# Will this change to a Trainium2 kernel pass its check?

The kernel runs 3 model parts in a row (nomic, lumina, bloom560) on the 8 cores of one Trainium2 chip. It is written with Tile and Bass and kept as a source tree under src/, which a build step joins into one file. The check builds it, runs it in the instruction-level simulator with the race detector on, and compares the outputs with a reference. The source before the change passes.

## The change

~~~diff
--- a/src/bloom/attention.py
+++ b/src/bloom/attention.py
@@ -7,7 +7,7 @@
 def prepare(core):
     t, v = core.t, core.nc.vector
     core.dve.by(v.memset(t["b_Q"][:, :, :], 0.0))
-    core.dve.by(v.memset(t["b_qk"][:, :], 0.0))
+    core.dve.by(v.memset(t["b_qk"][:, :, :, :], 0.0))
     core.dve.by(v.memset(t["b_one"][:, :], 1.0))
     core.dve.by(v.memset(t["b_ones"][:, :], 1.0))
 def loads(core):
@@ -15,16 +15,16 @@
     key = 4 * np.arange(128)[None, :] + np.arange(4)[:, None]
     table = core.nc.inline_tensor((PAST - key).reshape(1, PAST).astype(np.float32))
     after = core.now()
-    core.stream.load("b_alibi", t["b_alibi"][:, :], table[:, :].to_broadcast([32, PAST]), after)
-    for h in range(2):
-        src = core.ins["bloom560_slope"][h:h + 1].unsqueeze(0).to_broadcast([B, 1])
-        core.stream.load("b_slope", t["b_slope"][B * h:B * (h + 1), 0:1], src, after)
+    core.stream.load("b_alibi", t["b_alibi"][:, :], table[:, :].to_broadcast([128, PAST]), after)
+    core.stream.load("b_slope", t["b_slope"][:, :], core.ins["bloom560_slope"].unsqueeze(0).to_broadcast([128, 2]), after)
 def bias(core):
-    t, v = core.t, core.nc.vector
+    t, v, heads = core.t, core.nc.vector, core.c["spread_f32"]
     core.stream.need(v, "b_alibi", "b_slope")
-    stat = t["b_stat"]
-    core.dve.by(v.tensor_scalar_mul(stat[:, SLOPE:SLOPE + 1], t["b_slope"][:, 0:1], -1.0)).wait(v)
-    core.dve.by(v.tensor_scalar_mul(t["b_alibi"][:, :], t["b_alibi"][:, :], stat[:, SLOPE:SLOPE + 1]))
+    slope = t["b_stat"][:, SLOPE:SLOPE + 1]
+    core.dve.by(v.tensor_mul(slope, t["b_slope"][:, 0:1], heads[:, 0:1])).wait(v)
+    core.dve.by(v.scalar_tensor_tensor(slope, t["b_slope"][:, 1:2], heads[:, 64:65], slope, core.alu.mult, core.alu.add)).wait(v)
+    core.dve.by(v.tensor_scalar_mul(slope, slope, -1.0)).wait(v)
+    core.dve.by(v.tensor_scalar_mul(t["b_alibi"][:, :], t["b_alibi"][:, :], slope))
 def scores(core):
     t, v, pe = core.t, core.nc.vector, core.nc.tensor
     core.dve.mark().wait(v)
@@ -33,15 +33,18 @@
     for h in range(2):
         rows = slice(64 * h, 64 * (h + 1))
         core.dve.by(v.tensor_copy(flat[rows, B * h:B * h + 33 * (B - 1) + 1:33], q[rows, :]))
-        ready = core.dve.by(v.tensor_mul(t["b_qk"][rows, B * h:B * (h + 1)], q[rows, :], k[rows, :]))
+        four = lambda view: view[rows, :].unsqueeze(1).to_broadcast([64, 4, B])
+        ready = core.dve.by(v.tensor_mul(t["b_qk"][rows, :, h, :], four(q), four(k)))
     bank, small = core.side.next(), core.side.next()
-    ps = bank.take(pe)[0:32, :]
+    ps = bank.take(pe)
     ready.wait(pe)
     for m in core.kt_ready:
         m.wait(pe)
-    accumulate(core, ps, [(t["b_Q"][:, b, :], t["b_KT"][:, b, :]) for b in range(B)])
-    new = small.take(pe)[0:32, 0:1]
-    done = core.pe.by(accumulate(core, new, [(t["b_qk"][:, :], t["b_one"][:, :])]))
+    for i in range(4):
+        for c in range(4):
+            accumulate(core, ps[32 * c:32 * (c + 1), :], [(t["b_Q"][:, 4 * c + i, :], t["b_KT"][:, 4 * c + i, :])], start=i == 0, stop=i == 3)
+    new = small.take(pe)[:, 0:1]
+    done = core.pe.by(accumulate(core, new, [(t["b_qk"][:, :, :, :].rearrange("p c h b -> p (c h b)"), t["b_one"][:, :])]))
     yield
     stat, sc = t["b_stat"], t["b_scores"]
     done.wait(v)
@@ -56,12 +59,12 @@
     core.dve.by(v.reciprocal(stat[:, INV:INV + 1], stat[:, SUM:SUM + 1])).wait(v)
     core.dve.by(v.tensor_mul(stat[:, NEW:NEW + 1], t["b_P"][:, PAST:PAST + 1], stat[:, INV:INV + 1])).wait(v)
     for i, col in enumerate((INV, NEW)):
-        core.dve.by(v.tensor_scalar_mul(t["b_diag"][:, i, :], core.c["stack16_f32"][0:32, :], stat[:, col:col + 1]))
+        core.dve.by(v.tensor_scalar_mul(t["b_diag"][:, i, :], core.c["pick_f32"], stat[:, col:col + 1]))
     core.p_ready = done
 def mix(core):
     t, v, pe = core.t, core.nc.vector, core.nc.tensor
     bank = core.side.next()
-    ps = half_words(bank.take(pe))[:, 0:128].rearrange("p (j r) -> p j r", r=32)
+    ps = half_words(bank.take(pe))[:, 0:512].rearrange("p (j r) -> p j r", r=128)
     core.p_ready.wait(pe)
     done = core.pe.by(transposes(core, [(ps[:, j, :], t["b_P"][:, 128 * j:128 * (j + 1)]) for j in range(4)]))
     yield
@@ -73,12 +76,13 @@
     core.stream.need(pe, "b_V")
     turned.wait(pe)
     spread = ps[:, 64:64 + 2 * B]
-    accumulate(core, spread, [(core.c["spread_f32"][0:32, :], t["b_diag"][:, :, :].rearrange("p i b -> p (i b)"))])
+    accumulate(core, spread, [(core.c["spread_f32"], t["b_diag"][:, :, :].rearrange("p i b -> p (i b)"))])
     for part in range(4):
         for b in range(4 * part, 4 * part + 4):
             for h in range(2):
+                row = 32 * (b // 4) + B * h + b
                 accumulate(core, ps[64 * h:64 * (h + 1), b:b + 1],
-                           [(t["b_V"][:, b, h, 64 * j:64 * (j + 1)], t["b_PT"][:, j, B * h + b:B * h + b + 1]) for j in range(4)])
+                           [(t["b_V"][:, b, h, 64 * j:64 * (j + 1)], t["b_PT"][:, j, row:row + 1]) for j in range(4)])
         done = core.pe.by(core.last_matmul)
         yield
     done.wait(v)
--- a/src/bloom/out.py
+++ b/src/bloom/out.py
@@ -1,3 +1,4 @@
+from src.common.glu import two_halves
 from src.common.mm import accumulate
 from src.bloom.config import B, D, FT, KD
 from src.bloom.norm import norm
@@ -32,17 +33,11 @@
     bank.give(mark)
     core.hid_ready = core.on_act(t["b_hid"][:, :, :], t["b_pre"][:, :, :], "Gelu_apprx_tanh", (mark,))
 def parts(core, exchange):
-    t, v, pe = core.t, core.nc.vector, core.nc.tensor
+    t, pe = core.t, core.nc.tensor
     core.stream.need(pe, "b_wd")
     core.hid_ready.wait(pe)
-    for j in range(2):
-        cols = slice(512 * j, 512 * (j + 1))
-        bank = core.side.next()
-        ps = bank.take(pe)[0:B, :]
-        done = core.pe.by(accumulate(core, ps, [(t["b_hid"][:, m, :], t["b_wd"][:, m, cols]) for m in range(FT)]))
-        done.wait(v)
-        mark = core.dve.by(v.tensor_copy(t["b_part"][:, cols], ps))
-        bank.give(mark)
+    mark = two_halves(core, core.side.next(), B, [t["b_hid"][:, m, :] for m in range(FT)],
+                      lambda cols: [t["b_wd"][:, m, cols] for m in range(FT)], t["b_part"])
     return exchange.post("b_parts", lambda r: [(to, t["b_parts"][B * r:B * (r + 1), :], t["b_part"][:, :]) for to in range(8)], [mark])
 def total(core, came):
     t, v, pe = core.t, core.nc.vector, core.nc.tensor
--- a/src/bloom/plan.py
+++ b/src/bloom/plan.py
@@ -10,9 +10,9 @@
     Region(core, P_WORK, P_WORK + 6144, (L_FFN, END)).take("b_wqkv", [128, KD, 384], BF16)
     a = Region(core, P_WORK + 9216, S, (L_FFN, END))
     a.take("b_wu", [128, KD, 128 * FT], BF16)
-    a.take("b_scores", [32, PAST + 4], F32)
-    a.take("b_alibi", [32, PAST], F32)
-    a.take("b_P", [32, PAST + 4], BF16)
+    a.take("b_scores", [128, PAST + 4], F32)
+    a.take("b_alibi", [128, PAST], F32)
+    a.take("b_P", [128, PAST + 4], BF16)
     Region(core, F1, WO, (L_FFN, END)).take("b_wd", [128, FT, D], BF16)
     c = Region(core, F2 + 6144 + 3072 + 6528, P, (L_FFN, END))
     c.take("b_wo", [128, KD, 128], BF16)
@@ -31,12 +31,12 @@
     s.take("b_mom", [128, 3, B], F32)
     s.take("b_qkv", [128, 3, B], F32)
     s.take("b_Q", [128, B, 32], BF16)
-    s.take("b_qk", [128, 32], F32)
+    s.take("b_qk", [128, 4, 2, B], F32)
     s.take("b_one", [128, 1], F32)
-    s.take("b_slope", [32, 1], BF16)
-    s.take("b_stat", [32, 8], F32)
-    s.take("b_diag", [32, 2, B], F32)
-    s.take("b_PT", [128, 4, 32], BF16)
+    s.take("b_slope", [128, 2], BF16)
+    s.take("b_stat", [128, 8], F32)
+    s.take("b_diag", [128, 2, B], F32)
+    s.take("b_PT", [128, 4, 128], BF16)
     s.take("b_mix", [128, B], BF16)
     s.take("b_mid", [128, 2, B], F32)
     s.take("b_y", [128, B], F32)
--- a/src/common/attention.py
+++ b/src/common/attention.py
@@ -82,7 +82,9 @@
         self.units, maxima, self.beside = self._plan(order)
         for f in maxima:
             f()
+            self.core.warm(self.product, self.unit // 256)
     def open(self):
+        self.core.warm(self.product, 4)
         self._rows(*self.units[0])
     def run(self):
         units = len(self.units)
@@ -90,7 +92,8 @@
         later = {}
         for u in range(units):
             for kt in range(n):
-                step = kt + LAG if u == 0 else max(kt + LAG, RESUME + kt // 2)
+                resume = RESUME if self.beside[u] else RESUME + 1
+                step = kt + LAG if u == 0 else max(kt + LAG, resume + kt // 2)
                 later.setdefault(u * n + step, []).append((u, kt))
         for u in range(units):
             self.rows_ready.wait(self.core.nc.tensor)
--- a/src/common/consts.py
+++ b/src/common/consts.py
@@ -16,8 +16,8 @@
     stack = {n: (p[:, None] % n == np.arange(n)[None, :]) * 1.0 for n in (16, 32, 64)}
     narrow = dict(ident=np.eye(128), halves=halves, pairs=pairs, heads=(p[:, None] // E == p[None, :] // E) * 1.0,
                   stack32=stack[32], stack64=stack[64], stack16=stack[16])
-    wide = dict(ident=np.eye(128), stack16=stack[16], mean=np.full((128, 128), 1.0 / 1024),
-                spread=(p[:, None] // 16 == p[None, :] // E) * 1.0)
+    wide = dict(ident=np.eye(128), pick=stack[16] * (p[:, None] // 32 == np.arange(16)[None, :] // 4),
+                mean=np.full((128, 128), 1.0 / 1024), spread=(p[:, None] // 16 % 2 == p[None, :] // E) * 1.0)
     return narrow, wide
 def _load(core, region, name, parts):
     table = core.nc.inline_tensor(np.concatenate(list(parts.values()), axis=1).astype(np.float32))
@@ -29,7 +29,7 @@
     for name, a in parts.items():
         core.c[name + suffix] = tile[:, at:at + a.shape[1]]
         at += a.shape[1]
-def load(core, region, epsilons):
+def load(core, region, epsilons, tables):
     v, (narrow, wide) = core.nc.vector, _matrices()
     core.c = {}
     first = {"ident": wide.pop("ident")}
@@ -39,11 +39,12 @@
     core.stream.need(v, "ident_f32")
     core.c["ident"] = ident[:, :]
     core.ident_ready = core.dve.by(v.tensor_copy(ident[:, :], core.c["ident_f32"]))
+    tables()
     staged = _load(core, Region(core, STAGING, STAGING + 2560, (N_PREP, N_PREP)), "const", narrow)
     tile = region.take("const_bf16", list(staged.shape), BF16)
     _name(core, tile, narrow, "")
     _name(core, _load(core, region, "const_f32", wide), wide, "_f32")
-    core.cast = lambda: (core.stream.need(v, "const"), core.dve.by(v.tensor_copy(tile[:, :], staged[:, :])))
+    core.cast = lambda: (core.stream.need(v, "const", "const_f32"), core.stream.need(core.nc.tensor, "const_f32"), core.dve.by(v.tensor_copy(tile[:, :], staged[:, :])))
     eps = region.take("const_eps", [128, len(epsilons)], F32)
     for i, e in enumerate(epsilons):
         core.dve.by(v.memset(eps[:, i:i + 1], e))
--- a/src/common/glu.py
+++ b/src/common/glu.py
@@ -22,6 +22,18 @@
     banks[1].give(mark)
     s.give(mark)
     return mark
+def two_halves(core, bank, rows, lhsT, weights, out):
+    pe, v = core.nc.tensor, core.nc.vector
+    ps = bank.take(pe)
+    halves = [(ps[32 * j:32 * j + rows, :], weights(slice(512 * j, 512 * (j + 1)))) for j in range(2)]
+    for k, a in enumerate(lhsT):
+        for half, w in halves:
+            accumulate(core, half, [(a, w[k])], start=k == 0, stop=k == len(lhsT) - 1)
+    core.pe.by(core.last_matmul).wait(v)
+    for j, (half, _) in enumerate(halves):
+        mark = core.dve.by(v.tensor_copy(out[:, 512 * j:512 * (j + 1)], half))
+    bank.give(mark)
+    return mark
 def copy_out(core, on_act, out, ps, done):
     if on_act:
         return core.on_act(out, ps, "Copy", (done,))
--- a/src/lumina/ffn.py
+++ b/src/lumina/ffn.py
@@ -1,5 +1,5 @@
 from concourse import bass
-from src.common.glu import copy_out, tile
+from src.common.glu import copy_out, tile, two_halves
 from src.common.mm import accumulate
 from src.common.sems import Ring, Slot
 from src.lumina.config import BLOCK, EARLY, FT, KD, NEXT, PAIR
@@ -50,16 +50,12 @@
             units.load(2)
     return mark
 def early(core, exchange, ready):
-    t, pe, v = core.t, core.nc.tensor, core.nc.vector
+    t, pe = core.t, core.nc.tensor
     ready.wait(pe)
     core.stream.need(pe, "l_d0", "l_d1")
-    for j in range(2):
-        cols = slice(512 * j, 512 * (j + 1))
-        bank = core.side.next()
-        ps = bank.take(pe)[0:NEXT, :]
-        pairs = [(t["l_hidb"][:, m, :], core.l_units.view["d", m // 2][:, m % 2, cols]) for m in range(EARLY)]
-        mark = copy_out(core, False, t["l_bpart"][:, cols], ps, core.pe.by(accumulate(core, ps, pairs)))
-        bank.give(mark)
+    units = core.l_units.view
+    mark = two_halves(core, core.side.next(), NEXT, [t["l_hidb"][:, m, :] for m in range(EARLY)],
+                      lambda cols: [units["d", m // 2][:, m % 2, cols] for m in range(EARLY)], t["l_bpart"])
     return exchange.post("l_bparts", lambda r: [(to, t["l_bparts"][NEXT * r:NEXT * (r + 1), :], t["l_bpart"][:, :]) for to in range(8)], [mark])
 PIECES = ((0, 512), (512, 512), (1024, 256), (1280, 256))
 def _down(core, units, which, cols, ps, between):
--- a/src/nomic/inputs.py
+++ b/src/nomic/inputs.py
@@ -19,7 +19,7 @@
     for side, h in enumerate((pid & 1, (pid + 1) & 1)):
         for n, name in enumerate(("nomic_cos", "nomic_sin")):
             tab = core.ins[name]
-            load("tables", t["n_cs"][:, n, 5 * side:5 * side + 4, :], _side(tab[256:, :], h, 4).rearrange("i p c -> p i c"))
+            load("tables", t["n_cs"][:, n, 5 * side:5 * side + 4, :], _side(tab[256:, :], h, 128))
             load("tables", t["n_cs"][:, n, 5 * side + 4, :], _side(tab[0:256, :], h, 1)[0])
 def _projections(core, pid, names):
     w = core.t["n_wqkv"]
--- a/src/nomic/prep.py
+++ b/src/nomic/prep.py
@@ -44,7 +44,8 @@
         at = 4 * BLOCK * (tile // 5)
         out = t["n_tabT"][:, :, at:at + 4 * BLOCK].rearrange("p r (i j) -> p r i j", j=BLOCK)
         if count == 4:
-            pairs = [(out[:, r, :, 0:MAIN], ps.rearrange("p (i r c) -> p r i c", i=4, r=2)[:, r]) for r in range(2)]
+            pairs = [(out[:, r, :, 0:MAIN].rearrange("p i (q j) -> p i q j", j=4),
+                      ps.rearrange("p (j r i q) -> p r i q j", j=4, r=2, i=4)[:, r]) for r in range(2)]
         else:
             pairs = [(out[:, r, :, MAIN:], ps.rearrange("p (r i j) -> p r i j", r=2, i=4)[:, r]) for r in range(2)]
         marks = [_moved(core, n % 2 == 0, o, s, done) for o, s in pairs]
--- a/src/schedule.py
+++ b/src/schedule.py
@@ -35,8 +35,7 @@
 from src.nomic import prep, qkv as n_qkv
 from src.nomic.config import D, MAIN, REST, T, UNIT
 def begin(core, region):
-    consts.load(core, region, (1e-05, 1e-06))
-    n_in.tables(core)
+    consts.load(core, region, (1e-05, 1e-06), lambda: n_in.tables(core))
     n_in.early(core)
     core.params = Params(core, region)
     for name in ("g_a", "b_a", "g_m", "b_m"):
~~~

## Review

The change widens Bloom attention tiles, reorders constant loads, adds warm calls and merges two banks into one in two_halves. The first question is which files the source tree holds and where the memory regions, streams and banks are set.

~~~text
$ wc -l src/*
     1 src/NAME
    94 src/bloom/attention.py
    39 src/bloom/cache.py
    13 src/bloom/config.py
    31 src/bloom/norm.py
    63 src/bloom/out.py
    49 src/bloom/plan.py
    35 src/bloom/qkv.py
   206 src/build.py
    25 src/common/arena.py
   152 src/common/attention.py
    23 src/common/banks.py
    50 src/common/consts.py
    43 src/common/core.py
    83 src/common/exchange.py
    29 src/common/glu.py
     6 src/common/heads.py
     7 src/common/layout.py
    12 src/common/mm.py
    24 src/common/norms.py
    37 src/common/params.py
    88 src/common/rope.py
    36 src/common/sems.py
     1 src/common/stages.py
    21 src/common/stream.py
    20 src/common/topology.py
    31 src/lumina/attention.py
    16 src/lumina/config.py
    88 src/lumina/ffn.py
    25 src/lumina/finish.py
    60 src/lumina/fold.py
    27 src/lumina/handover.py
    31 src/lumina/inputs.py
    27 src/lumina/mod.py
    79 src/lumina/out_proj.py
    76 src/lumina/plan.py
    23 src/lumina/prep.py
    27 src/lumina/qkv.py
     8 src/main.py
    33 src/nomic/attention.py
    16 src/nomic/config.py
    59 src/nomic/ffn.py
    25 src/nomic/finish.py
    47 src/nomic/inputs.py
    64 src/nomic/out_proj.py
    57 src/nomic/plan.py
    51 src/nomic/prep.py
    25 src/nomic/qkv.py
   225 src/schedule.py
  2308 total
~~~

The list gave 2308 lines in 49 files, with src/bloom/plan.py and src/common/arena.py among them. The next question is how src/bloom/plan.py places the widened tiles and at which offsets and stage limits.

~~~text
$ cat -n src/bloom/plan.py | sed -n '1,49p'
1	from src.common.arena import Region
2	from src.common.core import BF16, F32
3	from src.common.layout import F1, F2, KEYS, P, P_WORK, S, WO
4	from src.common.stages import B_ATT, B_FFN, END, L_FFN, L_OUT, L_QKV, N_FIN, N_PREP
5	from src.bloom.config import B, D, FT, KD, PAST
6	def place(core):
7	    Region(core, KEYS, F1, (L_QKV, B_ATT)).take("b_KT", [128, B, PAST], BF16)
8	    Region(core, P, P + 16384, (L_OUT, B_ATT)).take("b_V", [128, B, 2, 256], BF16)
9	    Region(core, WO, F2, (N_FIN, N_FIN)).take("b_K", [128, B, 2, 256], BF16)
10	    Region(core, P_WORK, P_WORK + 6144, (L_FFN, END)).take("b_wqkv", [128, KD, 384], BF16)
11	    a = Region(core, P_WORK + 9216, S, (L_FFN, END))
12	    a.take("b_wu", [128, KD, 128 * FT], BF16)
13	    a.take("b_scores", [32, PAST + 4], F32)
14	    a.take("b_alibi", [32, PAST], F32)
15	    a.take("b_P", [32, PAST + 4], BF16)
16	    Region(core, F1, WO, (L_FFN, END)).take("b_wd", [128, FT, D], BF16)
17	    c = Region(core, F2 + 6144 + 3072 + 6528, P, (L_FFN, END))
18	    c.take("b_wo", [128, KD, 128], BF16)
19	    c.take("b_parts", [128, D], BF16)
20	    s = core.t["spare"]
21	    s.life = (L_FFN, END)
22	    r = core.t["small"]
23	    r.life = (N_PREP, END)
24	    r.take("b_mixes", [128, KD, B], BF16)
25	    r.take("b_ys", [128, KD, B], F32)
26	    s.take("b_xT", [128, KD, B], BF16)
27	    s.take("b_x", [128, KD, B], F32)
28	    s.take("b_c", [128, KD, B], F32)
29	    s.take("b_sq", [128, KD, B], F32)
30	    s.take("b_h", [128, KD, B], BF16)
31	    s.take("b_mom", [128, 3, B], F32)
32	    s.take("b_qkv", [128, 3, B], F32)
33	    s.take("b_Q", [128, B, 32], BF16)
34	    s.take("b_qk", [128, 32], F32)
35	    s.take("b_one", [128, 1], F32)
36	    s.take("b_slope", [32, 1], BF16)
37	    s.take("b_stat", [32, 8], F32)
38	    s.take("b_diag", [32, 2, B], F32)
39	    s.take("b_PT", [128, 4, 32], BF16)
40	    s.take("b_mix", [128, B], BF16)
41	    s.take("b_mid", [128, 2, B], F32)
42	    s.take("b_y", [128, B], F32)
43	    s.take("b_pre", [128, FT, B], F32)
44	    s.take("b_hid", [128, FT, B], BF16)
45	    s.take("b_bias", [1, D], BF16)
46	    s.take("b_ones", [1, B], BF16)
47	    e = Region(core, F2 + 6144, F2 + 15744, (B_FFN, END))
48	    e.take("b_part", [B, D], BF16)
49	    e.take("b_out", [B, D], BF16)
~~~

Lines 7 to 49 of src/bloom/plan.py place b_scores, b_alibi and b_P after b_wu in a region, and b_qk, b_stat and b_PT in the spare region. The next question is how src/common/attention.py orders begin, open, run and the banks it uses.

~~~text
$ cat -n src/common/attention.py | sed -n '1,80p'
1	from functools import partial
2	from concourse import mybir
3	from src.common.banks import BANK
4	from src.common.core import BF16, F32
5	from src.common.mm import accumulate
6	from src.common.sems import Ring, Slot
7	SCALE = 0.125
8	MAXROWS = slice(64, 66)
9	LAG, RESUME = 2, 5
10	def constants(KT, QT, V):
11	    return [(KT[64:128, :, :], 0.0), (QT[64:128, :, :], 0.0), (V[:, :, :, 64:128], 1.0), (KT[MAXROWS, :, :], -1.0)]
12	class Attention:
13	    def __init__(self, core, region, sums_region, queries, unit, keys, rows_on_dve):
14	        self.core, self.queries, self.unit, self.keys = core, queries, unit, keys
15	        self.tiles, self.per_head = keys // 128, queries // unit
16	        self.width = keys // (2 * -(-keys // (2 * BANK)))
17	        self.parts = keys // (2 * self.width)
18	        self.rows_on_dve = rows_on_dve
19	        qt = queries // 128
20	        self.part = region.take("att_part", [128, qt, 2 * self.parts, 3], F32)
21	        self.top = region.take("att_top", [128, qt, 3], F32)
22	        self.split = region.take("att_split", [128, qt, 2], BF16)
23	        self.scaled = []
24	        self.probs = Ring(Slot(region.take(f"att_p{i}", [128, unit], BF16)) for i in range(7))
25	        self.sums = Slot(sums_region.take("att_sums", [64, unit], F32))
26	    def bind(self, KT, QT, KA, QA, V, dest, wide, narrow, product):
27	        self.KT, self.QT, self.KA, self.QA, self.V, self.dest = KT, QT, KA, QA, V, dest
28	        self.wide, self.narrow, self.product = wide, narrow, product
29	    def _tiles(self, j):
30	        return range(-(-j * self.unit // 128), -(-(j + 1) * self.unit // 128))
31	    def _pair(self, q, p):
32	        at = p * self.width
33	        rows = (slice(0, 64), slice(64, 128))
34	        self._maxima([(self.QA[r, 128 * q:128 * (q + 1)], self.KA[r, at:at + self.width]) for r in rows], self.part[:, q, p, 0:2], "X")
35	    def _single(self, q, p):
36	        keys = [slice((2 * p + b) * self.width, (2 * p + b + 1) * self.width) for b in range(2)]
37	        self._maxima([(self.QT[:, 2, 128 * q:128 * (q + 1)], self.KT[:, 2, k]) for k in keys], self.part[:, q, p, 2:3], "XY")
38	    def _maxima(self, operands, out, axes):
39	        core, v = self.core, self.core.nc.vector
40	        slot = self.wide.next()
41	        pair = slot.take(core.nc.tensor)
42	        for b, (lhsT, rhs) in enumerate(operands):
43	            inst = accumulate(core, pair[:, b, 0:self.width], [(lhsT, rhs)])
44	        core.pe.by(inst).wait(v)
45	        slot.give(core.dve.by(v.tensor_reduce(out, pair[:, :, 0:self.width], getattr(mybir.AxisListType, axes), mybir.AluOpType.max)))
46	    def _rows(self, h, j):
47	        core, v, pe = self.core, self.core.nc.vector, self.core.nc.tensor
48	        first, last = self._tiles(j)[0], self._tiles(j)[-1] + 1
49	        parts = self.parts * (2 if h < 2 else 1)
50	        core.dve.mark().wait(v)
51	        top = self.part[:, first:last, 0, h]
52	        if parts > 1:
53	            top = self.top[:, first:last, h]
54	            view = self.part[:, first:last, 0:parts, h]
55	            core.dve.by(v.tensor_reduce(top, view, mybir.AxisListType.X, mybir.AluOpType.max)).wait(v)
56	        core.dve.by(v.tensor_copy(self.split[:, first:last, 0], top)).wait(v)
57	        ready = core.dve.by(v.tensor_sub(self.split[:, first:last, 1], top, self.split[:, first:last, 0]))
58	        slot = self.wide.next()
59	        pair = slot.take(pe)
60	        ready.wait(pe)
61	        for q in range(first, last):
62	            at = 128 * (q - first)
63	            inst = core.nc.tensor.matmul(pair[0:2, 0, at:at + 128], lhsT=self.split[:, q, :], rhs=core.c["ident"],
64	                                         start=True, stop=True)
65	        done = core.pe.by(inst)
66	        out, in_ = self.QT[MAXROWS, h, 128 * first:128 * last], pair[0:2, 0, 0:128 * (last - first)]
67	        if self.rows_on_dve:
68	            done.wait(v)
69	            mark = core.dve.by(v.tensor_copy(out, in_))
70	        else:
71	            mark = core.on_act(out, in_, "Copy", (done,))
72	        slot.give(mark)
73	        self.rows_ready = mark
74	    def _plan(self, order):
75	        a, b = order
76	        units = [(2, a), (2, b)] + [(h, j) for j in order for h in range(2)]
77	        pairs = {j: [partial(self._pair, q, p) for q in self._tiles(j) for p in range(2 * self.parts)] for j in order}
78	        singles = {j: [partial(self._single, q, p) for q in self._tiles(j) for p in range(self.parts)] for j in order}
79	        third, half = len(pairs[a]) // 4, len(pairs[b]) // 2
80	        return units, singles[a], [singles[b] + pairs[a][:third], pairs[a][third:], pairs[b][:half], pairs[b][half:], [], []]
~~~

Line 24 of src/common/attention.py gives seven probability slots. The next question is what the remaining half of src/common/attention.py does after begin and whether LAG, RESUME and beside bound the step.

~~~text
$ cat -n src/common/attention.py | sed -n '80,152p'
80	        return units, singles[a], [singles[b] + pairs[a][:third], pairs[a][third:], pairs[b][:half], pairs[b][half:], [], []]
81	    def begin(self, order):
82	        self.units, maxima, self.beside = self._plan(order)
83	        for f in maxima:
84	            f()
85	    def open(self):
86	        self._rows(*self.units[0])
87	    def run(self):
88	        units = len(self.units)
89	        exps, n = {}, self.tiles
90	        later = {}
91	        for u in range(units):
92	            for kt in range(n):
93	                step = kt + LAG if u == 0 else max(kt + LAG, RESUME + kt // 2)
94	                later.setdefault(u * n + step, []).append((u, kt))
95	        for u in range(units):
96	            self.rows_ready.wait(self.core.nc.tensor)
97	            at = {}
98	            for i, job in enumerate(self.beside[u]):
99	                at.setdefault(i * (n - 3) // len(self.beside[u]), []).append(job)
100	            for kt in range(n):
101	                self._scores(u, kt, exps)
102	                for pu, pkt in later.get(u * n + kt, []):
103	                    self._product(pu, pkt, exps)
104	                if u and kt == 1:
105	                    self._invert(u - 1)
106	                if u and kt == 2:
107	                    self._scale(u - 1)
108	                for f in at.get(kt, []):
109	                    f()
110	                if u + 1 < units and kt == n - 2:
111	                    self._rows(*self.units[u + 1])
112	        for step in range(units * n, units * n + n):
113	            for pu, pkt in later.get(step, []):
114	                self._product(pu, pkt, exps)
115	        self._invert(units - 1)
116	        self._scale(units - 1)
117	        return self.core.dve.mark()
118	    def _scores(self, u, kt, exps):
119	        core = self.core
120	        h, j = self.units[u]
121	        slot = self.narrow.next()
122	        ps = slot.take(core.nc.tensor)[:, 0:self.unit]
123	        done = core.pe.by(accumulate(core, ps, [(self.KT[:, h, 128 * kt:128 * (kt + 1)], self.QT[:, h, self.unit * j:self.unit * (j + 1)])]))
124	        p = self.probs.next()
125	        p.take(core.nc.scalar)
126	        mark = core.on_act(p.view[:, :], ps, "Exp", (done,), scale=SCALE)
127	        slot.give(mark)
128	        exps[u, kt] = (p, mark)
129	    def _product(self, u, kt, exps):
130	        core, h = self.core, self.units[u][0]
131	        p, mark = exps.pop((u, kt))
132	        if kt == 0:
133	            self.product.take(core.nc.tensor)
134	        mark.wait(core.nc.tensor)
135	        ps = self.product.view[:, 0:self.unit]
136	        inst = core.nc.tensor.matmul(ps, lhsT=self.V[:, kt, h, :], rhs=p.view[:, :], start=kt == 0, stop=kt == self.tiles - 1)
137	        done = core.pe.by(inst)
138	        p.give(done)
139	        self.multiplied = done
140	    def _invert(self, u):
141	        core, w = self.core, self.unit
142	        self.sums.take(core.nc.scalar)
143	        ln = core.on_act(self.sums.view[:, :], self.product.view[64:128, 0:w], "Ln", (self.multiplied,))
144	        self.inverse = core.on_act(self.sums.view[:, :], self.sums.view[:, :], "Exp", (ln,), scale=-1.0)
145	    def _scale(self, u):
146	        core, w, v = self.core, self.unit, self.core.nc.vector
147	        h, j = self.units[u]
148	        self.inverse.wait(v)
149	        mark = core.dve.by(v.tensor_mul(self.dest(h, slice(w * j, w * (j + 1))), self.product.view[0:64, 0:w], self.sums.view[:, :]))
150	        self.product.give(mark)
151	        self.sums.give(mark)
152	        self.scaled.append(mark)
~~~

Line 125 of src/common/attention.py takes a probability slot for the scalar engine. Lines 1 to 49 of src/bloom/plan.py did not show the checks on size. The next question is whether the Region class in src/common/arena.py refuses a region that overflows.

~~~text
$ cat -n src/common/arena.py | sed -n '1,25p'
1	from math import prod
2	from concourse import mybir
3	from src.common.layout import LOW
4	BASE, TOP = LOW, 229368
5	class Arena:
6	    def __init__(self, nc):
7	        assert nc.sbuf_base <= LOW, nc.sbuf_base
8	        self.nc, self.placed, self.tensors = nc, [], []
9	    def place(self, name, shape, dtype, offset, life):
10	        lo, hi = offset, offset + prod(shape[1:]) * mybir.dt.size(dtype)
11	        assert BASE <= lo and hi <= TOP, (name, lo, hi)
12	        first, last = life
13	        for other, lo2, hi2, first2, last2 in self.placed:
14	            assert hi <= lo2 or hi2 <= lo or last < first2 or last2 < first, f"{name} and {other} share bytes and stages"
15	        self.placed.append((name, lo, hi, first, last))
16	        self.tensors.append(self.nc.alloc_sbuf_tensor_at(name, shape, dtype, offset=offset))
17	        return self.tensors[-1]
18	class Region:
19	    def __init__(self, core, lo, hi, life):
20	        self.core, self.at, self.hi, self.life = core, lo, hi, life
21	    def take(self, name, shape, dtype, life=None):
22	        t = self.core.place(name, shape, dtype, self.at, life or self.life)
23	        self.at += -(-prod(shape[1:]) * mybir.dt.size(dtype) // 32) * 32
24	        assert self.at <= self.hi, f"{name} ends at {self.at}, the region at {self.hi}"
25	        return t
~~~

Line 22 of src/common/arena.py places a tile at the region's offset, which line 23 advances by bytes per partition alone, so the row growth from 32 to 128 changes no offset, and line 24 guards a region end. Hazards now named: table order in n_cs, one shared bank in two_halves, seven probability slots. The next question is how src/nomic/inputs.py forms _side.

~~~text
$ cat -n src/nomic/inputs.py | sed -n '1,30p'
1	from concourse import bass
2	from src.common.heads import columns
3	from src.nomic.config import D, MAIN, REST
4	def early(core):
5	    t, load, pid = core.t, core.stream.load, core.pid
6	    sides = (pid & 1, (pid + 1) & 1)
7	    for side, h in enumerate(sides):
8	        mains = _side(core.ins["nomic_x"][256:, :], h, 4).rearrange("i p c -> p i c")
9	        for i in (0, 2):
10	            load(f"x{5 * side + i}", t["n_x_nat"][:, 5 * side + i:5 * side + i + 2, 0:D], mains[:, i:i + 2, :])
11	        load(f"x{5 * side + 4}", t["n_x_nat"][:, 5 * side + 4, 0:D], _side(core.ins["nomic_x"][0:256, :], h, 1)[0])
12	        if side == 0:
13	            _projections(core, pid, ("w_kA", "w_qA"))
14	    _projections(core, pid, ("w_B", "w_v"))
15	def _side(rows, h, tiles):
16	    return rows.rearrange("(two i p) c -> two i p c", two=2, i=tiles)[bass.ds(h, 1)].squeeze(0)
17	def tables(core):
18	    t, load, pid = core.t, core.front.load, core.front_pid
19	    for side, h in enumerate((pid & 1, (pid + 1) & 1)):
20	        for n, name in enumerate(("nomic_cos", "nomic_sin")):
21	            tab = core.ins[name]
22	            load("tables", t["n_cs"][:, n, 5 * side:5 * side + 4, :], _side(tab[256:, :], h, 4).rearrange("i p c -> p i c"))
23	            load("tables", t["n_cs"][:, n, 5 * side + 4, :], _side(tab[0:256, :], h, 1)[0])
24	def _projections(core, pid, names):
25	    w = core.t["n_wqkv"]
26	    pair, single = columns((pid >> 1) & 1)
27	    views = {n: core.ins[f"nomic_w_{n}"].rearrange("(k p) c -> p k c", p=128) for n in "qkv"}
28	    for name, at, source, first, n in (("w_kA", 0, "k", pair, 128), ("w_qA", 128, "q", pair, 128), ("w_B", 256, "q", single, 64),
29	                                       ("w_B", 320, "k", single, 64), ("w_v", 384, "v", pair, 128), ("w_v", 512, "v", single, 64)):
30	        if name in names:
~~~

The next question is how src/nomic/prep.py transposes the table tiles and how the patched copy maps columns.

~~~text
$ cat -n src/nomic/prep.py | sed -n '1,51p'
1	from src.common.banks import half_words
2	from src.common.core import BF16
3	from src.common.mm import transposes
4	from src.nomic.config import BLOCK, D, KD, MAIN, REST
5	def _places(tensor, tile):
6	    side, i = divmod(tile, 5)
7	    at = 4 * BLOCK * side
8	    if i < 4:
9	        return tensor[:, :, at + BLOCK * i:at + BLOCK * i + MAIN]
10	    return tensor[:, :, at:at + 4 * BLOCK].rearrange("p k (i j) -> p k i j", j=BLOCK)[:, :, :, MAIN:]
11	def _moved(core, on_dve, out, in_, done):
12	    if on_dve:
13	        done.wait(core.nc.vector)
14	        return core.dve.by(core.nc.vector.tensor_copy(out, in_))
15	    return core.on_act(out, in_, "Copy", (done,))
16	def tables(core):
17	    v, cs, x = core.nc.vector, core.t["n_cs"], core.t["n_x_nat"]
18	    core.stream.need(v, "tables")
19	    for n in range(2):
20	        out = x[:, :, D + 128 * n:D + 128 * (n + 1)].rearrange("p t (r c) -> p t r c", c=32)
21	        core.dve.by(v.tensor_copy(out, cs[:, n, :, :].unsqueeze(2).to_broadcast([128, 10, 4, 32])))
22	    return core.dve.mark()
23	def turn_x(core, ring, tiles):
24	    t, pe = core.t, core.nc.tensor
25	    for tile in tiles:
26	        core.stream.need(pe, f"x{tile - tile % 5 % 2 if tile % 5 < 4 else tile}")
27	        bank = ring.next()
28	        ps = half_words(bank.take(pe))[:, 0:D].rearrange("p (k c) -> p k c", c=128)
29	        done = core.pe.by(transposes(core, [(ps[:, k, :], t["n_x_nat"][:, tile, 128 * k:128 * (k + 1)]) for k in range(KD)]))
30	        out = _places(t["n_xT"], tile)
31	        src = ps if tile % 5 < 4 else ps.rearrange("p k (i j) -> p k i j", j=REST)
32	        bank.give(_moved(core, tile % 2 == 0, out, src, done))
33	        core.warm(core.banks.slot[4], 2)
34	def turn_tables(core, ring, ready):
35	    t, pe = core.t, core.nc.tensor
36	    ready.wait(pe)
37	    for n, tile in enumerate((0, 5, 4, 9)):
38	        count = 4 if tile % 5 == 0 else 1
39	        bank = ring.next()
40	        ps = half_words(bank.take(pe))[:, 0:256 * count]
41	        moves = [(ps[:, 256 * i + 128 * r:256 * i + 128 * (r + 1)], t["n_x_nat"][:, tile + i, D + 128 * r:D + 128 * (r + 1)])
42	                 for i in range(count) for r in range(2)]
43	        done = core.pe.by(transposes(core, moves))
44	        at = 4 * BLOCK * (tile // 5)
45	        out = t["n_tabT"][:, :, at:at + 4 * BLOCK].rearrange("p r (i j) -> p r i j", j=BLOCK)
46	        if count == 4:
47	            pairs = [(out[:, r, :, 0:MAIN], ps.rearrange("p (i r c) -> p r i c", i=4, r=2)[:, r]) for r in range(2)]
48	        else:
49	            pairs = [(out[:, r, :, MAIN:], ps.rearrange("p (r i j) -> p r i j", r=2, i=4)[:, r]) for r in range(2)]
50	        marks = [_moved(core, n % 2 == 0, o, s, done) for o, s in pairs]
51	        bank.give(marks[-1])
~~~

The lines of src/nomic/prep.py and inputs.py agree: with q = 32i+q', row 4q+t lands in block i of out at place 4q'+t. The next question is in which order the banks that src/bloom/attention.py draws from core.side are taken and given and what reads the widened tiles.

~~~text
$ cat -n src/bloom/attention.py | sed -n '1,80p'
1	import numpy as np
2	from concourse import mybir
3	from src.common.banks import half_words
4	from src.common.mm import accumulate, transposes
5	from src.bloom.config import B, PAST, SCALE
6	TOP, SUM, INV, NEW, SLOPE = range(5)
7	def prepare(core):
8	    t, v = core.t, core.nc.vector
9	    core.dve.by(v.memset(t["b_Q"][:, :, :], 0.0))
10	    core.dve.by(v.memset(t["b_qk"][:, :], 0.0))
11	    core.dve.by(v.memset(t["b_one"][:, :], 1.0))
12	    core.dve.by(v.memset(t["b_ones"][:, :], 1.0))
13	def loads(core):
14	    t = core.t
15	    key = 4 * np.arange(128)[None, :] + np.arange(4)[:, None]
16	    table = core.nc.inline_tensor((PAST - key).reshape(1, PAST).astype(np.float32))
17	    after = core.now()
18	    core.stream.load("b_alibi", t["b_alibi"][:, :], table[:, :].to_broadcast([32, PAST]), after)
19	    for h in range(2):
20	        src = core.ins["bloom560_slope"][h:h + 1].unsqueeze(0).to_broadcast([B, 1])
21	        core.stream.load("b_slope", t["b_slope"][B * h:B * (h + 1), 0:1], src, after)
22	def bias(core):
23	    t, v = core.t, core.nc.vector
24	    core.stream.need(v, "b_alibi", "b_slope")
25	    stat = t["b_stat"]
26	    core.dve.by(v.tensor_scalar_mul(stat[:, SLOPE:SLOPE + 1], t["b_slope"][:, 0:1], -1.0)).wait(v)
27	    core.dve.by(v.tensor_scalar_mul(t["b_alibi"][:, :], t["b_alibi"][:, :], stat[:, SLOPE:SLOPE + 1]))
28	def scores(core):
29	    t, v, pe = core.t, core.nc.vector, core.nc.tensor
30	    core.dve.mark().wait(v)
31	    q, k = t["b_qkv"][:, 0, :], t["b_qkv"][:, 1, :]
32	    flat = t["b_Q"][:, :, :].rearrange("p b c -> p (b c)")
33	    for h in range(2):
34	        rows = slice(64 * h, 64 * (h + 1))
35	        core.dve.by(v.tensor_copy(flat[rows, B * h:B * h + 33 * (B - 1) + 1:33], q[rows, :]))
36	        ready = core.dve.by(v.tensor_mul(t["b_qk"][rows, B * h:B * (h + 1)], q[rows, :], k[rows, :]))
37	    bank, small = core.side.next(), core.side.next()
38	    ps = bank.take(pe)[0:32, :]
39	    ready.wait(pe)
40	    for m in core.kt_ready:
41	        m.wait(pe)
42	    accumulate(core, ps, [(t["b_Q"][:, b, :], t["b_KT"][:, b, :]) for b in range(B)])
43	    new = small.take(pe)[0:32, 0:1]
44	    done = core.pe.by(accumulate(core, new, [(t["b_qk"][:, :], t["b_one"][:, :])]))
45	    yield
46	    stat, sc = t["b_stat"], t["b_scores"]
47	    done.wait(v)
48	    core.dve.by(v.scalar_tensor_tensor(sc[:, 0:PAST], ps, SCALE, t["b_alibi"][:, :], core.alu.mult, core.alu.add))
49	    mark = core.dve.by(v.tensor_scalar_mul(sc[:, PAST:PAST + 1], new, SCALE))
50	    bank.give(mark)
51	    small.give(mark)
52	    mark.wait(v)
53	    top = core.dve.by(v.tensor_reduce(stat[:, TOP:TOP + 1], sc[:, 0:PAST + 1], mybir.AxisListType.X, mybir.AluOpType.max, negate=True))
54	    done = core.on_act(t["b_P"][:, 0:PAST + 1], sc[:, 0:PAST + 1], "Exp", (top,), bias=stat[:, TOP:TOP + 1], accum_out=stat[:, SUM:SUM + 1])
55	    done.wait(v)
56	    core.dve.by(v.reciprocal(stat[:, INV:INV + 1], stat[:, SUM:SUM + 1])).wait(v)
57	    core.dve.by(v.tensor_mul(stat[:, NEW:NEW + 1], t["b_P"][:, PAST:PAST + 1], stat[:, INV:INV + 1])).wait(v)
58	    for i, col in enumerate((INV, NEW)):
59	        core.dve.by(v.tensor_scalar_mul(t["b_diag"][:, i, :], core.c["stack16_f32"][0:32, :], stat[:, col:col + 1]))
60	    core.p_ready = done
61	def mix(core):
62	    t, v, pe = core.t, core.nc.vector, core.nc.tensor
63	    bank = core.side.next()
64	    ps = half_words(bank.take(pe))[:, 0:128].rearrange("p (j r) -> p j r", r=32)
65	    core.p_ready.wait(pe)
66	    done = core.pe.by(transposes(core, [(ps[:, j, :], t["b_P"][:, 128 * j:128 * (j + 1)]) for j in range(4)]))
67	    yield
68	    done.wait(v)
69	    turned = core.dve.by(v.tensor_copy(t["b_PT"][:, :, :], ps))
70	    bank.give(turned)
71	    bank = core.side.next()
72	    ps = bank.take(pe)
73	    core.stream.need(pe, "b_V")
74	    turned.wait(pe)
75	    spread = ps[:, 64:64 + 2 * B]
76	    accumulate(core, spread, [(core.c["spread_f32"][0:32, :], t["b_diag"][:, :, :].rearrange("p i b -> p (i b)"))])
77	    for part in range(4):
78	        for b in range(4 * part, 4 * part + 4):
79	            for h in range(2):
80	                accumulate(core, ps[64 * h:64 * (h + 1), b:b + 1],
~~~

The lines of src/bloom/attention.py and src/common/attention.py were not enough to tell how accumulate passes start and stop. The next question is how src/common/mm.py does so and sets last_matmul.

~~~text
$ cat -n src/common/mm.py | sed -n '1,12p'
1	def accumulate(core, out, pairs, start=True, stop=True, **kw):
2	    last = len(pairs) - 1
3	    for i, (lhsT, rhs) in enumerate(pairs):
4	        inst = core.nc.tensor.matmul(out, lhsT=lhsT, rhs=rhs, start=start and i == 0, stop=stop and i == last, **kw)
5	    core.last_matmul = inst
6	    return inst
7	def transposes(core, moves):
8	    ident = core.c["ident"]
9	    for out, in_ in moves:
10	        rows = in_.shape[0]
11	        inst = core.nc.tensor.transpose(out, in_, ident[0:rows, 0:rows])
12	    return inst
~~~

Open: interleaved groups in one bank. The next question is what docs say of output partitions, accumulation groups and zeroing within one PSUM bank.

~~~text
$ grep -rnE 'accumulation group|start=True|partition (offset|start)|0, 32, 64|96|pending|zero region|same bank' docs
(library or docs, not printed)
~~~

The docs grep pointed to engines/06-advanced-details.md line 154: on TRN2 the first matmul of a group resets has_written bits, and no data, in its output's bank for those 32-partition quadrants that it writes, so the bits of halves at 0 and 32 are apart. Open: the Lumina bank and key count that bound steps. The next question is what src/lumina/attention.py binds as product and passes as keys.

~~~text
$ grep -rnE . src/lumina/attention.py
1:from src.common.attention import Attention, constants
2:from src.common.heads import head_slots
3:from src.lumina.config import BLOCK, T, UNIT
4:def surround(core, exchange, after):
5:    t = core.t
6:    for view, value in constants(t["l_KT"], t["l_QT"], t["l_V"]):
7:        after = [exchange.chore(lambda pool, view=view, value=value: pool.memset(view, value), after)]
8:    return after[0]
9:def bound(core):
10:    t = core.t
11:    att = Attention(core, t["l_att_at"], t["l_att_at"], T, UNIT, T, rows_on_dve=False)
12:    def dest(h, cols):
13:        return t["l_mixA"][64 * h:64 * (h + 1), cols] if h < 2 else t["l_mixB"][:, cols]
14:    att.bind(t["l_KT"], t["l_QT"], t["l_KA"], t["l_QA"], t["l_V"], dest, core.banks.wide(0, 2), core.banks.ring(4, 5, 6), core.banks.slot[7])
15:    return att
16:def send(core, exchange, scaled):
17:    t = core.t
18:    def moves(which, slots):
19:        def of(r):
20:            pair, (tile, row) = head_slots(r)
21:            out = []
22:            for s in slots:
23:                cols = slice(BLOCK * s, BLOCK * (s + 1))
24:                if which == "A":
25:                    out.append((r ^ s, t["l_mixT"][:, pair, :], t["l_mixA"][:, cols]))
26:                else:
27:                    out.append((r ^ s, t["l_mixT"][row:row + 64, tile, :], t["l_mixB"][:, cols]))
28:            return out
29:        return of
30:    return [exchange.post("l_mix_b", moves("B", range(8)), [scaled[1]]), exchange.post("l_mix_far", moves("A", range(4, 8)), [scaled[3]]),
31:            exchange.post("l_mix_near", moves("A", range(4)), [scaled[5]])]
~~~

Lines 4 to 14 of src/lumina/attention.py bind bank 7 and pass T as keys. The next question is what src/lumina/config.py gives for T and UNIT.

~~~text
$ cat -n src/lumina/config.py | sed -n '1,16p'
1	T, D, FF, E = 1024, 1536, 4096, 64
2	KD, KX = D // 128, D // 256
3	HEADS = 3
4	BLOCK, PAIR = 128, 256
5	NEXT, EARLY = 16, 4
6	UNIT = 512
7	FT = FF // 2 // 128
8	QUARTER = D // 4
9	MODS = 9
10	EPS = 1e-06
11	ABH = ("core_a", "core_b", "hbm")
12	SHARDS = {
13	    "lumina_w_mod": (None, ABH), "lumina_b_mod": (ABH,),
14	    "lumina_w_q": (None, ABH), "lumina_w_k": (None, ABH), "lumina_w_v": (None, ABH),
15	    "lumina_w_gate": (None, "hbm"), "lumina_w_up": (None, "hbm"), "lumina_w_down": ("hbm", None),
16	}
~~~

T = 1024 gives n = 8, so the last step is max(9, 6+3) = 9 = n+1. Every named hazard that was worked through closes. The question now is whether the check confirms that the changed kernel passes.

## Verdict

1. Attention scores move from 32 to 128 rows. Row 32(b//4)+16h+b holds head h of batch b; other rows are finite and pick masks them. spread, slope and b_PT use the same row.
2. Interleaved groups share a bank but write quadrants 0, 32, 64 and 96; by the docs page the has_written bits are reset per bank and quadrant on TRN2. two_halves uses 0 and 32, with one give after the last DVE copy.
3. Memory: arena.py line 23 ignores rows, so the row growth from 32 to 128 changes no offset.
4. Tables: n_cs tile t at partition q holds row 4q+t; the new copy writes 4(32i+q')+t = 128i+4q'+t, the natural order. cast now waits for const_f32 on DVE and PE.
5. RESUME+1: the score at kt 6 takes the seventh probability slot, last held by the previous unit's kt n-1, whose product ran at kt 1. For n = 8 the last step is max(9, 9) = n+1, before _invert; n = 10 gives 11.
6. The heaviest risk, open groups in one bank, closes on the quadrant rule.

Forecast: passes.

## The check

~~~text
tile_stack_nomic_lumina_bloom560.py: 47 modules, 2161 lines
Relative error of output 0 in the simulator: 4.426e-03
Relative error of output 1 in the simulator: 5.024e-03
Relative error of output 2 in the simulator: 6.356e-03
1 passed
~~~

## What the pass rests on

The check passed, though a pass does not show why. Line 80 of src/common/attention.py leaves units 4 and 5 without beside jobs, so those resume at kt 6. The question is whether six probability slots instead of seven expose that delay to the race detector.

Seven probability slots cover RESUME + 1. In units 4 and 5 _scores(u, 6) is emitted before _product(u, 0), both at step 6. With six slots the Exp at kt 6 takes the slot of (u, 0), whose owed mark is still that of an older product. The scalar engine may then overwrite that slot while the tensor engine has not yet read it, because _product(u, 0) follows on the tensor engine and waits for the Exp of kt 0 and for the product bank (line 133), not for the Exp of kt 6. With RESUME the product ran at step 5, so six slots would have sufficed.

~~~diff
--- a/src/common/attention.py
+++ b/src/common/attention.py
@@ -21,7 +21,7 @@
         self.top = region.take("att_top", [128, qt, 3], F32)
         self.split = region.take("att_split", [128, qt, 2], BF16)
         self.scaled = []
-        self.probs = Ring(Slot(region.take(f"att_p{i}", [128, unit], BF16)) for i in range(7))
+        self.probs = Ring(Slot(region.take(f"att_p{i}", [128, unit], BF16)) for i in range(6))
         self.sums = Slot(sums_region.take("att_sums", [64, unit], F32))
     def bind(self, KT, QT, KA, QA, V, dest, wide, narrow, product):
         self.KT, self.QT, self.KA, self.QA, self.V, self.dest = KT, QT, KA, QA, V, dest
~~~

Data race: the race detector raises RaceCondition on att_p0 or another att_p tile in the nomic attention, between the Exp activation of unit 4, kt 6 and the product matmul of unit 4, kt 0.

~~~text
tile_stack_nomic_lumina_bloom560.py: 47 modules, 2161 lines
E   concourse.bass_interp.WorkerRaceCondition: Worker process crashed during simulation: 1 (exit code 1), 2 (exit code 1), 3 (exit code 1), 4 (exit code 1), 5 (exit code 1), 6 (exit code 1), 7 (exit code 1), 8 (exit code 1)
E   Worker 1 raised bass_rust.RaceCondition: Single-core race (core 0)
E   WRITE(timed_kernel/att_p4_925) without proper synchronization with prior op READ(timed_kernel/att_p4_925) which is PE instruction #410, but this WRITE is only synchronized with PE instructions through #409.
E   Prior Instruction I-1423 :  PE Matmult wait:S[dve]>=124 out=[dt.float32@psum_all_set+3584:[[4096, 128], [1, 320]]] in=[dt.bfloat16@timed_kernel/att_p4_925_set:[[320, 128], [1, 320]], dt.bfloat16@timed_kernel/n_V_126_set:[[3840, 128], [1, 128]]] start_tensor_calc=True stop_tensor_calc=False tile_size=(128, 128) tile_position=(0, 0)  update:S[pe]++1 layer=timed_kernel
E   Current Instruction I-1421 : ACT Activation wait:S[pe]>=167 out=[dt.bfloat16@timed_kernel/att_p4_925_set:[[320, 128], [1, 320]]] in=[dt.float32@psum_all_set+2560:[[4096, 128], [1, 320]], 0, 0.125, 0] func=ActivationFunctionType.Exp  update:S[act]++1 layer=timed_kernel
E   Prior READ AP: PhysicalAccessPattern(ap=[[320, 128], [1, 320]], offset=0, dtype=dt.bfloat16, dynamic_ap_info=None, memref='timed_kernel/att_p4_925', memsetref='timed_kernel/att_p4_925_set', shape_register=None, bass_ap=None)
E   Current WRITE AP: PhysicalAccessPattern(ap=[[320, 128], [1, 320]], offset=0, dtype=dt.bfloat16, dynamic_ap_info=None, memref='timed_kernel/att_p4_925', memsetref='timed_kernel/att_p4_925_set', shape_register=None, bass_ap=None)
E   Shadow view of prior READ:456
E   Shadow view of current WRITE:456
E   Prior Instruction Traceback:
E     File "test_sim_stack_nomic_lumina_bloom560.py", line 1161, in test_tile_stack_nomic_lumina_bloom560
E       _rtest()
E     File "test_sim_stack_nomic_lumina_bloom560.py", line 867, in test_tile_stack_nomic_lumina_bloom560
E       _ret = tile_stack_nomic_lumina_bloom560_kernel(tc, ins, outs)
E     File "src/main.py:8, in tile_stack_nomic_lumina_bloom560_kernel
E       schedule__run(tc, ins, outs)
E     File "src/schedule.py:217, in schedule__run
E       schedule__lumina(core, exchange, *schedule__nomic(core, exchange))
E     File "src/schedule.py:84, in schedule__nomic
E       att.run()
E     File "src/common/attention.py:106, in run
E       self._product(pu, pkt, exps)
E     File "src/common/attention.py:139, in _product
E       inst = core.nc.tensor.matmul(ps, lhsT=self.V[:, kt, h, :], rhs=p.view[:, :], start=kt == 0, stop=kt == self.tiles - 1)
E   Current Instruction Traceback:
E     File "test_sim_stack_nomic_lumina_bloom560.py", line 1161, in test_tile_stack_nomic_lumina_bloom560
E       _rtest()
E     File "test_sim_stack_nomic_lumina_bloom560.py", line 867, in test_tile_stack_nomic_lumina_bloom560
E       _ret = tile_stack_nomic_lumina_bloom560_kernel(tc, ins, outs)
E     File "src/main.py:8, in tile_stack_nomic_lumina_bloom560_kernel
E       schedule__run(tc, ins, outs)
E     File "src/schedule.py:217, in schedule__run
E       schedule__lumina(core, exchange, *schedule__nomic(core, exchange))
E     File "src/schedule.py:84, in schedule__nomic
E       att.run()
E     File "src/common/attention.py:104, in run
E       self._scores(u, kt, exps)
E     File "src/common/attention.py:129, in _scores
E       mark = core.on_act(p.view[:, :], ps, "Exp", (done,), scale=common_attention__SCALE)
E     File "src/common/core.py:43, in on_act
E       return self.act.by(self.nc.scalar.activation(out, in_, getattr(common_core__mybir.ActivationFunctionType, func), **kw))
E   caused by RuntimeError: in instruction I-1421: OpDebugInfo(OpDebugInfoData { op_name: None, tensorizer_id: None, filename: Some("tile_stack_nomic_lumina_bloom560.py"), lineno: Some(211), bass_funcname: Some("common_core__Core.on_act"), kernel_name: Some("test_tile_stack_nomic_lumina_bloom560:timed_kernel"), 
E   (The other workers' errors are in this exception's `raised`, and on stderr.)
1 failed
~~~

## Why

In src/common/attention.py, units 4 and 5 have an empty beside list, so the change starts their products at kt 6 instead of 5, and _scores(u, 6) is emitted before _product(u, 0). With seven att_p slots its Exp takes the slot of the previous unit's kt n-1, whose product was emitted at kt 1 of unit u. With six slots the race detector raised RaceCondition on att_p4: the Exp write was synchronized with PE instructions through #409, while the product matmul reading that slot was #410. That run isolates the slot count alone; the Bloom rows, two_halves, the table order and the warm calls were not tested separately.

In these runs, attention held where the product reading a slot's previous contents was emitted before the Exp that reused the slot, and failed where one was emitted after.

Read before the verdict: src/bloom/plan.py:1-49, src/common/attention.py:1-80, src/common/attention.py:80-152, src/common/arena.py:1-25, src/nomic/inputs.py:1-30, src/nomic/prep.py:1-51, src/bloom/attention.py:1-80, src/common/mm.py:1-12, src/lumina/config.py:1-16.
